# Will this change to a Trainium2 kernel pass its check?

The kernel runs 3 model parts in a row (bertl, olmo1, exaone) on the 8 cores of one Trainium2 chip. It is written with Tile and Bass and kept as a source tree under src/, which a build step joins into one file. The check builds it, runs it in the instruction-level simulator with the race detector on, and compares the outputs with a reference. The source before the change passes.

## The change

~~~diff
--- a/src/bertl/norm_a.py
+++ b/src/bertl/norm_a.py
@@ -1,16 +1,12 @@
 from src.bertl import plan
 from src.bertl.config import BA, EPS, GA, TOK
 from src.common import norms
-from src.common.banks import work
 from src.common.kit import ACT, ALU, over_tiles
 def run(k):
     x1, root, vec = k.t["x1"], k.t["rstd"], k.t["b_vec"]
-    arrived = []
-    for m in range(8):
-        b, r = work(plan.W_OUT + m)
-        arrived.append((k.free[b], r + 1))
-    norms.center(k, x1[:], x1[:], k.t["ones_f"][:], 8, TOK, plan.L_NORM_A, arrived)
+    norms.center(k, x1[:], x1[:], 8, TOK, plan.L_NORM_A)
     norms.deviation(k, x1[:], k.t["sq"][:], root, k.t["ones_h"][:, 0, :], k.t["eps"][:, EPS : EPS + 1], 8, TOK, plan.L_NORM_A + 1, 0)
+    k.dve.wait_ge(k.sem("rooted"), 1)
     k.dve.tensor_tensor(x1[:], x1[:], over_tiles(root[:, 1, :], 8), ALU.mult).then_inc(k.sem("b_normed"))
     k.act.wait_ge(k.sem("b_normed"), 1)
     k.dve.wait_ge(k.sem("b_normed"), 1)
--- a/src/bertl/norm_m.py
+++ b/src/bertl/norm_m.py
@@ -1,16 +1,16 @@
 from src.bertl import plan
 from src.bertl.config import BM, EPS, GM, TOK
 from src.common import norms
-from src.common.banks import hold
+from src.common.banks import emptied, hold
 from src.common.kit import ACT, ALU, over_tiles
 def run(k):
     y, root, vec = k.t["y"], k.t["rstd"], k.t["b_vec"]
-    arrived = []
     for m in range(8):
-        b, r = hold(plan.L_DOWN + m // 4)
-        arrived.append((k.free[b], r + 1) if m % 4 == 3 else (k.sem("b_y"), m - m // 4 + 1))
-    norms.center(k, y[:], y[:], k.t["ones_f"][:], 8, TOK, plan.L_NORM_M, arrived)
+        k.pe.wait_ge(*(emptied(k, hold, plan.L_DOWN + m // 4) if m % 4 == 3 else (k.sem("b_y"), m - m // 4 + 1)))
+        norms.mean_tile(k, y, k.t["ones_f"][:], 8, m, TOK, plan.L_NORM_M)
+    norms.center(k, y[:], y[:], 8, TOK, plan.L_NORM_M)
     norms.deviation(k, y[:], k.t["sq"][:], root, k.t["ones_h"][:, 0, :], k.t["eps"][:, EPS : EPS + 1], 8, TOK, plan.L_NORM_M + 1, 1)
+    k.dve.wait_ge(k.sem("rooted"), 2)
     k.dve.tensor_tensor(y[:], y[:], over_tiles(root[:, 1, :], 8), ALU.mult).then_inc(k.sem("b_normed"))
     k.act.wait_ge(k.sem("b_normed"), 2)
     k.dve.wait_ge(k.sem("b_normed"), 2)
--- a/src/bertl/oproj.py
+++ b/src/bertl/oproj.py
@@ -1,6 +1,7 @@
 from src.bertl import plan
 from src.bertl.config import BO, TOK
-from src.common.banks import hold, turn, work
+from src.common import norms
+from src.common.banks import emptied, hold, work
 from src.common.exchange import ARRIVED, scatter
 from src.common.kit import ALU
 from src.common.stream import fetched, rows_view, slot
@@ -21,6 +22,12 @@
             w = rows_view(slot(k, plan.N_O + kk // 4), 4, 1024)
             mm = k.pe.matmul(k.bank[b][:, :TOK], w[:, kk % 4, m * 128 : m * 128 + 128], mixr[:, :, kk // 2, kk % 2, :], start=kk == 0, stop=kk == 7)
         mm.then_inc(k.ready[b])
+        if m:
+            mean(k, m - 1)
         k.dve.wait_ge(k.ready[b], r + 1)
         k.dve.scalar_tensor_tensor(k.t["x1"][:, m, :], k.bank[b][:, :TOK], k.t["b_vec"][:, BO + m : BO + m + 1], k.t["xot"][:, m, :], ALU.add, ALU.add).then_inc(k.free[b])
+    mean(k, 7)
+def mean(k, m):
+    k.pe.wait_ge(*emptied(k, work, plan.W_OUT + m))
+    norms.mean_tile(k, k.t["x1"], k.t["ones_f"][:], 8, m, TOK, plan.L_NORM_A)
 
--- a/src/bertl/qkv.py
+++ b/src/bertl/qkv.py
@@ -4,8 +4,8 @@
 from src.common.banks import turn, work
 from src.common.kit import ACT, ALU
 from src.common.stream import fetched, rows_view, slot
-def run(k):
-    xt, vec = k.t["xt"], k.t["b_vec"]
+def project_qk(k):
+    xt = k.t["xt"]
     qk = slot(k, plan.N_QK)
     weights = (rows_view(qk[:, :2048], 8, 256), rows_view(qk[:, 2048:], 8, 256))
     fetched(k, k.pe, plan.N_QK)
@@ -17,7 +17,8 @@
             j = u % 2
             mm = k.pe.matmul(k.bank[b][:, :384], weights[u // 2][:, m, j * 128 : j * 128 + 128], xt[:, m, :], start=m == 0, stop=m == 7)
         mm.then_inc(k.ready[b])
-    wv = rows_view(slot(k, plan.N_V), 8, 256)
+def project_v(k):
+    xt, wv = k.t["xt"], rows_view(slot(k, plan.N_V), 8, 256)
     fetched(k, k.pe, plan.N_V)
     for t in range(3):
         b, r = work(plan.W_QKV + 4 + t)
@@ -25,10 +26,12 @@
         for m in range(8):
             mm = k.pe.matmul(k.bank[b][:, :256], xt[:, m, t * 128 : t * 128 + 128], wv[:, m, :], start=m == 0, stop=m == 7)
         mm.then_inc(k.ready[b])
+def copy_out(k):
+    vec = k.t["b_vec"]
     b, r = turn(plan.T_VEC)
     k.dve.wait_ge(k.free[b], r + 1)
     k.dve.tensor_scalar(k.t["scaled_bq"][:], vec[:, BQ : BQ + 2], 0.125, None, ALU.mult).then_inc(k.sem("tab_done"))
-    k.act.wait_ge(k.sem("tab_done"), 6)
+    k.act.wait_ge(k.sem("tab_done"), 7)
     for u in range(4):
         b, r = work(plan.W_QKV + u)
         k.act.wait_ge(k.ready[b], r + 1)
--- a/src/bertl/rows.py
+++ b/src/bertl/rows.py
@@ -1,6 +1,6 @@
 from src.bertl import plan
 from src.common.banks import half_words, turn
-from src.common.exchange import gather
+from src.common.exchange import to_rank0
 def run(k):
     b, r = turn(plan.T_ROWS)
     out = half_words(k, b)
@@ -12,5 +12,9 @@
     k.dve.wait_ge(k.ready[b], r + 1)
     k.dve.tensor_copy(k.t["y0_rows"][:], out[:96, :]).then_inc(k.free[b])
     k.pool.wait_ge(k.free[b], r + 1)
-    gather(k, k.dram["y0"][:, :, :], k.t["y0_rows"][:], "r_y0", "R p f -> S R p f")
+    to_rank0(k, lambda rank: own(k, rank), k.t["y0_rows"][:], "r_y0")
+    k.act.wait_ge(k.free[b], r + 1)
+    k.act.dma_start(out=own(k, 0), in_=k.t["y0_rows"][:]).then_inc(k.sem("y0_own"), 16)
+def own(k, rank):
+    return k.dram["y0"].rearrange("(t s c) n -> s t c n", s=8, c=16)[rank]
 
--- a/src/common/arena.py
+++ b/src/common/arena.py
@@ -22,6 +22,7 @@
     "mean64": (10528, [128, 128], F32),
     "hid3": (11040, [128, 4, 16], BF),
     "one_col": (11168, [128, 1], F32),
+    "unused": (11200, [128, 1], F32),
 }
 BERTL = {
     "tab_f": (0, [128, 612], F32),
@@ -73,7 +74,10 @@
     "mix2": (47104, [128, 2, 8, 2, 2, 16], BF),
     "mixr2": (49152, [128, 2, 8, 64], BF),
     "y1t": (51200, [128, 4, 16, 16], BF),
-    "y1_rows": (53248, [16, 2, 2048], BF),
+    "rows0": (53248, [128, 2048], BF),
+    "rows1": (57344, [128, 2048], BF),
+    "rows2": (0, [128, 2048], BF),
+    "rows3": (4096, [128, 2048], BF),
     "kt": (61440, [128, 8, 1024], BF),
     "ones_g": (77824, [128, 128], F32),
 }
--- a/src/common/constants.py
+++ b/src/common/constants.py
@@ -1,4 +1,5 @@
 from src.common.banks import half_words, turn
+from src.common.kit import ACT
 from src.common.tables import CAST, CAST_COLS
 EPS = (1e-5, 1e-6)
 def fetch(k):
@@ -7,6 +8,9 @@
 def make(k):
     k.dve.wait_ge(k.sem("tab_in"), 16)
     k.dve.tensor_copy(k.t["tab"][:], k.t["tab_f"][:]).then_inc(k.sem("tab_done"))
+    k.dve.memset(k.t["unused"][:], 1.0).then_inc(k.sem("tab_done"))
+    k.act.wait_ge(k.sem("tab_done"), 2)
+    k.act.activation(k.t["unused"][:], k.t["unused"][:], ACT.Ln)
     k.dve.memset(k.t["ones_g"][:], 1 / 2048)
     k.dve.memset(k.t["one_row"][:], 1.0)
     k.dve.memset(k.t["one_col"][:], 1.0)
@@ -16,12 +20,12 @@
         k.dve.memset(k.t["eps"][:, i : i + 1], EPS[i]).then_inc(k.sem("tab_done"))
     k.dve.memset(k.t["scaled_bq"][:], 0.0).then_inc(k.sem("tab_done"))
     k.tab = {n: k.t["tab"][:, a : a + w] for n, (a, w) in CAST_COLS.items()}
-def fetch_rows(k, raw, vectors, sem):
+def fetch_rows(k, engine, raw, vectors, sem):
     at = 0
     for v in vectors:
         rows = v.rearrange("(r p) -> r p", p=128)
         n = rows.shape[0]
-        k.act.dma_start(out=raw[at : at + n, :], in_=rows).then_inc(k.sem(sem), 16)
+        engine.dma_start(out=raw[at : at + n, :], in_=rows).then_inc(k.sem(sem), 16)
         at += n
 def to_columns(k, raw, out, n, sem, count, u):
     b, r = turn(u)
--- a/src/common/exchange.py
+++ b/src/common/exchange.py
@@ -1,5 +1,22 @@
-from src.common.kit import GROUPS
+from concourse.replica_groups import get_cc_xor_peer_info
+from src.common.kit import CORES, GROUPS
 ARRIVED = 16
+def route(logical):
+    rank = logical % CORES
+    return get_cc_xor_peer_info(logical, rank) if rank else None
+AT_RANK0 = sum(route(r).peer_dma_mask.bit_count() for r in range(1, CORES))
+def to_rank0(k, place, src, arrival):
+    for arm in k.pool.switch_core_id(n=128):
+        peer = route(arm.logical)
+        if peer:
+            k.pool.remote_dma(place(arm.logical % CORES), src, remote_sem=k.sem(arrival), local_sem=k.sem("rows_sent"), pid=peer.peer_pid,
+                              routing_id=peer.peer_routing_id, dma_engine_mask=peer.peer_dma_mask)
+            k.pool.sem_inc(k.sem(arrival), AT_RANK0)
+def rows_sent(k, sends):
+    for arm in k.pool.switch_core_id(n=128):
+        peer = route(arm.logical)
+        if peer:
+            k.pool.wait_ge(k.sem("rows_sent"), sends * peer.peer_dma_mask.bit_count())
 def scatter(k, out, src, arrival, pattern, first=False, sent="sent"):
     return k.pool.remote_dma_broadcast_einops(out, src, remote_sem=k.sem(arrival), local_sem=k.sem(sent), rearrange=pattern,
                                               bir_kernel_barrier=GROUPS if first else None)
--- a/src/common/norms.py
+++ b/src/common/norms.py
@@ -1,18 +1,18 @@
-from src.common.banks import hold
+from src.common.banks import emptied, filled, hold
 from src.common.kit import ACT, ALU, over_tiles
-def center(k, x, out, ones, n, tok, u, arrived):
+def mean_tile(k, x, ones, n, m, tok, u):
     b, r = hold(u)
-    ps = k.bank[b][:, :tok]
-    k.pe.wait_ge(k.free[b], r)
-    for m in range(n):
-        k.pe.wait_ge(*arrived[m])
-        mm = k.pe.matmul(ps, ones, x[:, m, :], start=m == 0, stop=m == n - 1)
-    mm.then_inc(k.ready[b])
-    k.dve.wait_ge(k.ready[b], r + 1)
-    k.dve.tensor_tensor(out, x, over_tiles(ps, n), ALU.subtract).then_inc(k.free[b])
+    if m == 0:
+        k.pe.wait_ge(k.free[b], r)
+    mm = k.pe.matmul(k.bank[b][:, :tok], ones, x[:, m, :], start=m == 0, stop=m == n - 1)
+    if m == n - 1:
+        mm.then_inc(k.ready[b])
+def center(k, x, out, n, tok, u):
+    b, r = hold(u)
+    k.dve.wait_ge(*filled(k, hold, u))
+    k.dve.tensor_tensor(out, x, over_tiles(k.bank[b][:, :tok], n), ALU.subtract).then_inc(k.free[b])
 def deviation(k, x, sq, root, ones, eps, n, tok, u, nth):
-    b, r = hold(u - 1)
-    k.act.wait_ge(k.free[b], r + 1)
+    k.act.wait_ge(*emptied(k, hold, u - 1))
     k.act.activation(sq, x, ACT.Square).then_inc(k.sem("squared"))
     b, r = hold(u)
     ps = k.bank[b][:, :tok]
@@ -21,9 +21,10 @@
     for m in range(n):
         mm = k.pe.matmul(ps, ones, sq[:, m, :], start=m == 0, stop=m == n - 1)
     mm.then_inc(k.ready[b])
-    k.act.wait_ge(k.ready[b], r + 1)
-    k.act.activation(root[:, 0, :tok], ps, ACT.Sqrt, bias=eps).then_inc(k.free[b])
-    k.dve.wait_ge(k.free[b], r + 1)
-    k.dve.reciprocal(root[:, 1, :tok], root[:, 0, :tok]).then_inc(k.sem("rooted"))
-    k.dve.wait_ge(k.sem("rooted"), nth + 1)
+    rsqrt(k, ps, root[:, 0, :tok], root[:, 1, :tok], eps, filled(k, hold, u), k.free[b], emptied(k, hold, u), k.sem("rooted"))
+def rsqrt(k, ps, log, out, eps, ready, free, freed, done):
+    k.act.wait_ge(*ready)
+    k.act.activation(log, ps, ACT.Ln, bias=eps).then_inc(free)
+    k.act.wait_ge(*freed)
+    k.act.activation(out, log, ACT.Exp, scale=-0.5).then_inc(done)
 
--- a/src/exaone/loads.py
+++ b/src/exaone/loads.py
@@ -30,13 +30,13 @@
 def fetch_small(k):
     w, small = tensors(k), k.sem("e_small_in")
     table = k.nc.inline_tensor(KEPT)
-    k.act.dma_start(out=k.t["mean64"][:], in_=table[:, :128]).then_inc(small, 16)
-    k.act.dma_start(out=k.t["dup"][:], in_=table[:, 128:].rearrange("p (a w c) -> p a w c", a=2, w=3)).then_inc(small, 16)
+    k.pool.dma_start(out=k.t["mean64"][:], in_=table[:, :128]).then_inc(small, 16)
+    k.pool.dma_start(out=k.t["dup"][:], in_=table[:, 128:].rearrange("p (a w c) -> p a w c", a=2, w=3)).then_inc(small, 16)
     for z, n in enumerate(("cos", "sin")):
-        k.act.dma_start(out=k.t["cs_raw"][0:1, z, :], in_=w[n][0:1, :]).then_inc(small, 16)
+        k.pool.dma_start(out=k.t["cs_raw"][0:1, z, :], in_=w[n][0:1, :]).then_inc(small, 16)
     for z, n in enumerate(("g_qn", "g_kn")):
         for a in range(2):
-            k.act.dma_start(out=k.t["gain_raw"][z : z + 1, a, :], in_=w[n].rearrange("(o d) -> o d", o=1)).then_inc(small, 16)
-    fetch_rows(k, k.t["e_raw"], [w["g_a2"], w["g_m2"]], "e_small_in")
+            k.pool.dma_start(out=k.t["gain_raw"][z : z + 1, a, :], in_=w[n].rearrange("(o d) -> o d", o=1)).then_inc(small, 16)
+    fetch_rows(k, k.pool, k.t["e_raw"], [w["g_a2"], w["g_m2"]], "e_small_in")
 SMALL = 16 * 10
 
--- a/src/exaone/plan.py
+++ b/src/exaone/plan.py
@@ -9,4 +9,5 @@
 N_GU = N_O + 1
 N_DOWN = N_GU + 4
 N_END = N_DOWN + 2
+SENT = 16 * 6
 
--- a/src/exaone/project_out.py
+++ b/src/exaone/project_out.py
@@ -1,4 +1,5 @@
 from src.common.banks import emptied, filled, work
+from src.common.norms import rsqrt
 from src.common.exchange import ARRIVED, gather
 from src.common.kit import ACT, ALU, X, over_tiles, over_tokens
 from src.common.stream import fetched, rows_view, slot
@@ -38,17 +39,14 @@
     mm.then_inc(k.ready[b])
     k.act.wait_ge(k.ready[b], r + 1)
     k.act.activation(k.t["sq3"][:].rearrange("p m b -> p (m b)"), y, ACT.Square).then_inc(k.sem("e_rms"))
-    k.dve.wait_ge(k.sem("e_rms"), 3 * nth + 1)
+    k.dve.wait_ge(k.sem("e_rms"), 2 * nth + 1)
     k.dve.tensor_reduce(k.t["part3"][:], k.t["sq3"][:].rearrange("p m b -> p b m"), X, ALU.add).then_inc(k.sem("e_rms"))
     b2, r2 = work(u + 1)
-    k.pe.wait_ge(k.sem("e_rms"), 3 * nth + 2)
+    k.pe.wait_ge(k.sem("e_rms"), 2 * nth + 2)
     k.pe.wait_ge(k.free[b2], r2)
     k.pe.matmul(k.bank[b2][:, :16], k.t["ones_g"][:], k.t["part3"][:], start=True, stop=True).then_inc(k.ready[b2])
-    k.act.wait_ge(k.ready[b2], r2 + 1)
-    k.act.activation(root[:, 0, :16], k.bank[b2][:, :16], ACT.Sqrt, bias=k.t["eps"][:, EPS : EPS + 1]).then_inc(k.free[b2])
-    k.dve.wait_ge(*emptied(k, work, u + 1))
-    k.dve.reciprocal(root[:, 1, :16], root[:, 0, :16]).then_inc(k.sem("e_rms"))
-    k.dve.wait_ge(k.sem("e_rms"), 3 * nth + 3)
+    rsqrt(k, k.bank[b2][:, :16], root[:, 0, :16], root[:, 1, :16], k.t["eps"][:, EPS : EPS + 1], filled(k, work, u + 1), k.free[b2], emptied(k, work, u + 1), k.sem("e_root"))
+    k.dve.wait_ge(k.sem("e_root"), nth + 2)
     k.dve.tensor_tensor(t3[:], y.rearrange("p (m b) -> p m b", m=16), over_tiles(root[:, 1, :16], 16), ALU.mult).then_inc(k.free[b])
     k.dve.wait_ge(*emptied(k, work, u))
     k.dve.tensor_tensor(t3[:], t3[:], over_tokens(k.t["e_vec"][:, gain : gain + 16], 16), ALU.mult).then_inc(k.sem("e_t3"))
--- a/src/exaone/query.py
+++ b/src/exaone/query.py
@@ -1,11 +1,13 @@
 from src.common.banks import emptied, filled, work
 from src.common.exchange import ARRIVED, gather
+from src.common.norms import rsqrt
 from src.common.kit import ACT, ALU, over_tiles
 from src.common.stream import fetched, rows_view, slot
 from src.exaone import plan
 from src.exaone.config import EPS
 from src.tail import base
 def hand_over(k):
+    k.pool.wait_ge(k.sem("sent"), plan.SENT)
     k.pool.wait_ge(*emptied(k, work, base("red", 0)))
     gather(k, k.t["x3e"][:], k.t["y1t"][:, 0].rearrange("p m c -> p (m c)"), "r_e_x", "R p f -> S p R f")
 def rows_in(k):
@@ -46,17 +48,14 @@
     k.pe.wait_ge(k.sem("e_sq"), 1)
     k.pe.wait_ge(k.free[b], r)
     k.pe.matmul(k.bank[b][:, :48], k.t["mean64"][:], k.t["qf_sq"][:], start=True, stop=True).then_inc(k.ready[b])
-    k.act.wait_ge(k.ready[b], r + 1)
-    k.act.activation(root[:, 0], k.bank[b][:, :48], ACT.Sqrt, bias=k.t["eps"][:, EPS : EPS + 1]).then_inc(k.free[b])
-    k.dve.wait_ge(*emptied(k, work, base("head_norm")))
-    k.dve.reciprocal(root[:, 1], root[:, 0]).then_inc(k.sem("e_qf"))
-    k.dve.wait_ge(k.sem("e_qf"), 2)
+    rsqrt(k, k.bank[b][:, :48], root[:, 0], root[:, 1], k.t["eps"][:, EPS : EPS + 1], (k.ready[b], r + 1), k.free[b], (k.free[b], r + 1), k.sem("e_root"))
+    k.dve.wait_ge(k.sem("e_root"), 1)
     k.dve.tensor_tensor(qf, qf, root[:, 1], ALU.mult).then_inc(k.sem("e_qf"))
 def rotate(k):
     b, r = work(base("rotate"))
     ps = k.bank[b][:, :80].rearrange("p (h b) -> p h b", h=5)
     k.pe.wait_ge(k.sem("e_turn"), 7)
-    k.pe.wait_ge(k.sem("e_qf"), 3)
+    k.pe.wait_ge(k.sem("e_qf"), 2)
     k.pe.wait_ge(k.free[b], r)
     for par in range(2):
         k.pe.matmul(ps[:, 2 * par : 2 * par + 2, :], k.t["turn"][:, par, :], k.t["qf"][:, :2], start=True, stop=True)
--- a/src/olmo1/down.py
+++ b/src/olmo1/down.py
@@ -4,31 +4,30 @@
 from src.olmo1 import plan
 from src.tail import base
 CREDIT = 16
-def run(k, t):
-    half, u = t // 2, base("down", t)
-    for i in range(4, 8):
-        k.pe.wait_ge(*emptied(k, work, base("gu", half, i)))
-    for n in range(4):
-        b, r = work(u + n)
-        k.pe.wait_ge(k.free[b], r)
-        for kk in range(8):
-            if n == 0 and kk % 2 == 0:
-                fetched(k, k.pe, plan.N_DOWN + kk // 2)
-            w = rows_view(slot(k, plan.N_DOWN + kk // 2), 2, 2048)
-            x = k.t["hid2"][:, kk, t % 2 * 128 : t % 2 * 128 + 128]
-            mm = k.pe.matmul(k.bank[b], x, w[:, kk % 2, n * 512 : n * 512 + 512], start=kk == 0, stop=kk == 7)
-        mm.then_inc(k.ready[b])
-        engine = (k.act, k.dve)[n % 2]
-        engine.wait_ge(k.ready[b], r + 1)
-        if t >= 1 and n < 2:
-            engine.wait_ge(k.sem(f"o_sent{t - 1}"), 16)
-        dst = k.t["part"][:, n * 512 : n * 512 + 512]
-        copy = k.act.copy(dst, k.bank[b]) if n % 2 == 0 else k.dve.tensor_copy(dst, k.bank[b])
-        copy.then_inc(k.free[b])
-    send(k, t)
+def run(k, t, n):
+    b, r = work(base("down", t, n))
+    if n == 0:
+        for i in range(4, 8):
+            k.pe.wait_ge(*emptied(k, work, base("gu", t // 2, i)))
+    k.pe.wait_ge(k.free[b], r)
+    for kk in range(8):
+        if n == 0 and kk % 2 == 0:
+            fetched(k, k.pe, plan.N_DOWN + kk // 2)
+        w = rows_view(slot(k, plan.N_DOWN + kk // 2), 2, 2048)
+        mm = k.pe.matmul(k.bank[b], k.t["hid2"][:, kk, t % 2 * 128 : t % 2 * 128 + 128], w[:, kk % 2, n * 512 : n * 512 + 512], start=kk == 0, stop=kk == 7)
+    mm.then_inc(k.ready[b])
+    engine = (k.act, k.dve)[n % 2]
+    engine.wait_ge(k.ready[b], r + 1)
+    if t >= 1 and n < 2:
+        engine.wait_ge(k.sem(f"o_sent{t - 1}"), 16)
+    dst = k.t["part"][:, n * 512 : n * 512 + 512]
+    copy = k.act.copy(dst, k.bank[b]) if n % 2 == 0 else k.dve.tensor_copy(dst, k.bank[b])
+    copy.then_inc(k.free[b])
+    if n == 3:
+        send(k, t)
 def send(k, t):
     for n in range(4):
-        k.pool.wait_ge(*emptied(k, work, base("down", t) + n))
+        k.pool.wait_ge(*emptied(k, work, base("down", t, n)))
     if t >= 2:
         k.pool.wait_ge(k.sem(f"r_o_credit{t - 2}"), CREDIT)
     scatter(k, k.t["recv"][:, t % 2, :], k.t["part"][:], f"r_o_part{t}", "R (S c) f -> S (R c) f", sent=f"o_sent{t}")
--- a/src/olmo1/handoff.py
+++ b/src/olmo1/handoff.py
@@ -6,8 +6,12 @@
 def run(k):
     y0, n0, root = k.t["y0"][:, :, 32:96], k.t["n0"], k.t["root2"]
     ones = k.t["ones_h"][:, 0, :]
-    norms.center(k, y0, n0[:], ones, 8, TOK, plan.L_NORM, [(k.sem("b_y0"), 8)] * 8)
+    k.pe.wait_ge(k.sem("b_y0"), 8)
+    for m in range(8):
+        norms.mean_tile(k, y0, ones, 8, m, TOK, plan.L_NORM)
+    norms.center(k, y0, n0[:], 8, TOK, plan.L_NORM)
     norms.deviation(k, n0[:], k.t["n0_sq"][:], root, ones, k.t["eps"][:, EPS : EPS + 1], 8, TOK, plan.L_NORM + 1, plan.NTH)
+    k.dve.wait_ge(k.sem("rooted"), plan.NTH + 1)
     k.dve.tensor_tensor(k.t["nb"][:], n0[:], over_tiles(root[:, 1, :], 8), ALU.mult).then_inc(k.sem("o_nb"))
     k.pool.wait_ge(k.sem("o_nb"), 1)
     gather(k, k.t["nt"][:].rearrange("p s m c -> p s (m c)"), k.t["nb"][:].rearrange("p m c -> p (m c)"), "r_o_n", "R p f -> S p R f")
--- a/src/olmo1/loads.py
+++ b/src/olmo1/loads.py
@@ -7,18 +7,18 @@
     w = tensors(k)
     used = [filled(k, work, plan.W_QKV + plan.QKV_ORDER.index(n)) for n in ("q1", "k1", "v3")]
     out = [block(k, plan.N_QKV + z, w[n], 16, 256, used[z]) for z, n in enumerate(("w_q", "w_k", "w_v"))]
+    out += keys
     for i in range(8):
         out.append(block(k, plan.N_O + i, w["w_o"][i * 256 : i * 256 + 256, :], 2, 2048, filled(k, work, plan.W_OUT + 7)))
-    out += keys
     for q in range(4):
         for z, n in enumerate(("w_gate", "w_up")):
             out.append(block(k, plan.N_GU + 2 * q + z, w[n][:, q * 256 : q * 256 + 256], 16, 256, filled(k, work, base("gu", 1, 2 * q + 1))))
     for i in range(4):
-        out.append(block(k, plan.N_DOWN + i, w["w_down"][i * 256 : i * 256 + 256, :], 2, 2048, filled(k, work, base("down", 3) + 3)))
+        out.append(block(k, plan.N_DOWN + i, w["w_down"][i * 256 : i * 256 + 256, :], 2, 2048, filled(k, work, base("down", 3, 3))))
     return out
 def fetch_small(k):
     w = tensors(k)
     for z, n in enumerate(("cos", "sin")):
         for a in range(2):
-            k.act.dma_start(out=k.t["trig_raw"][:, z, :, a, :], in_=w[n].rearrange("(t p) d -> p t d", p=128)).then_inc(k.sem("o_trig_in"), 16)
+            k.pool.dma_start(out=k.t["trig_raw"][:, z, :, a, :], in_=w[n].rearrange("(t p) d -> p t d", p=128)).then_inc(k.sem("o_trig_in"), 16)
 
--- a/src/olmo1/norm_m.py
+++ b/src/olmo1/norm_m.py
@@ -7,9 +7,13 @@
 def run(k, half):
     x, c, root = k.t["x2"][:, :, half * 32 : half * 32 + 32], k.t["c2"][:, half], k.t["root2"]
     u = plan.L_NORM_M + 2 * half
-    arrived = [emptied(k, work, plan.W_OUT + 4 * half + m // 4) for m in range(16)]
-    norms.center(k, x, c, k.t["ones_g"][:], 16, 32, u, arrived)
+    for m in range(16):
+        if m % 4 == 0:
+            k.pe.wait_ge(*emptied(k, work, plan.W_OUT + 4 * half + m // 4))
+        norms.mean_tile(k, x, k.t["ones_g"][:], 16, m, 32, u)
+    norms.center(k, x, c, 16, 32, u)
     norms.deviation(k, c, k.t["sq2"][:, half], root, k.t["ones_h"][:, 1, :], k.t["eps"][:, EPS : EPS + 1], 16, 32, u + 1, plan.NTH + 1 + half)
+    k.dve.wait_ge(k.sem("rooted"), plan.NTH + 2 + half)
     k.dve.tensor_tensor(c, c, over_tiles(root[:, 1, :32], 16), ALU.mult).then_inc(k.sem("o_normed"))
     k.dve.wait_ge(k.sem("o_normed"), half + 1)
     k.dve.tensor_tensor(k.t["hb"][:, half], c, over_tokens(k.t["o_vec"][:, GM : GM + 16], 32), ALU.mult).then_inc(k.sem("o_hb"))
--- a/src/olmo1/plan.py
+++ b/src/olmo1/plan.py
@@ -6,17 +6,17 @@
 W_END = W_OUT + 8
 T_VEC = before.T_NEXT
 T_TRIG = T_VEC + 1
-T_ATT = before.T_END
-T_KEYS = T_ATT + 8
-T_END = T_KEYS + 8
+T_KEYS = before.T_END
+T_ATT = T_KEYS + 8
+T_END = T_ATT + 8
 L_NORM = before.L_END
 L_MIX = L_NORM + 2
 L_NORM_M = L_MIX + 4
 L_END = L_NORM_M + 4
 N_QKV = before.N_END
-N_O = N_QKV + 3
-N_KEYS = N_O + 8
-N_GU = N_KEYS + 2
+N_KEYS = N_QKV + 3
+N_O = N_KEYS + 2
+N_GU = N_O + 8
 N_DOWN = N_GU + 8
 N_END = N_DOWN + 4
 NTH = 2
--- a/src/olmo1/reduce.py
+++ b/src/olmo1/reduce.py
@@ -1,5 +1,5 @@
 from src.common.banks import emptied, filled, half_words, turn, work
-from src.common.exchange import ARRIVED, gather, give_credit
+from src.common.exchange import ARRIVED, give_credit, to_rank0
 from src.common.kit import ALU
 from src.tail import base
 def run(k, t):
@@ -17,7 +17,7 @@
         give_credit(k, f"r_o_credit{t}")
 def rows(k, t):
     k.pe.wait_ge(*emptied(k, work, base("red", t)))
-    dst = k.t["y1_rows"][:, t % 2, :]
+    dst = k.t[f"rows{t}"][:16, :]
     for z in range(2):
         u = base("rows", t, ring=1) + z
         b, r = turn(u)
@@ -27,11 +27,9 @@
         last.then_inc(k.ready[b])
         engine = (k.act, k.dve)[z]
         engine.wait_ge(*filled(k, turn, u))
-        if t >= 2:
-            engine.wait_ge(k.sem(f"o_rows_sent{t - 2}"), 16)
         out, src = dst[:, z * 1024 : z * 1024 + 1024], half_words(k, b)[:16, :]
         copy = k.act.copy(out, src) if z == 0 else k.dve.tensor_copy(out, src)
         copy.then_inc(k.free[b])
         k.pool.wait_ge(*emptied(k, turn, u))
-    gather(k, k.dram[f"y1_{t}"][:, :, :], dst, f"r_y1_{t}", "R c f -> S R c f", sent=f"o_rows_sent{t}")
+    to_rank0(k, lambda rank: k.t[f"rows{t}"][16 * rank : 16 * rank + 16, :], dst, f"r_y1_{t}")
 
--- a/src/schedule.py
+++ b/src/schedule.py
@@ -1,3 +1,4 @@
+from concourse import mybir
 from src.bertl import attention as b_attention
 from src.bertl import ffn as b_ffn
 from src.bertl import loads as b_loads
@@ -11,7 +12,8 @@
 from src.bertl.config import VECTORS as B_VECTORS
 from src.bertl.config import tensors as b_tensors
 from src.common import arena, banks, constants, stream
-from src.common.kit import BF, Kit
+from src.common.exchange import AT_RANK0, rows_sent
+from src.common.kit import BF, CORES, Kit
 from src.exaone import ffn as e_ffn
 from src.exaone import final as e_final
 from src.exaone import keys as e_keys
@@ -41,23 +43,25 @@
     arena.place(k)
     banks.place(k)
     pid = k.sp.partition_id()
-    k.dram["y0"] = nc.dram_tensor("y0_every", [8, 96, 1024], BF)
-    done = {(k.sem("r_y0"), 16): [k.dram["y0"][:, :, :]]}
+    k.dram["y0"] = nc.dram_tensor("y0_rows_dram", [768, 1024], BF)
+    rows = [k.t[f"rows{t}"] for t in range(4)]
+    done = {(k.sem("r_y0"), AT_RANK0): [k.dram["y0"][:, :]], (k.sem("y0_own"), 16): [k.dram["y0"][:, :]], (k.sem("y2_done"), 1): [k.t["y2_rows"][:]]}
     for t in range(4):
-        k.dram[f"y1_{t}"] = nc.dram_tensor(f"y1_every{t}", [8, 16, 2048], BF)
-        done[k.sem(f"r_y1_{t}"), 16] = [k.dram[f"y1_{t}"][:, :, :]]
-    done |= {(k.sem("end"), 1): [t[:] for n, t in k.t.items() if n not in ("e_vec", "e_gain", "turn")] + [k.psum[:]]}
-    with tc.tile_critical(name="layers", done=done):
+        done[k.sem(f"r_y1_{t}"), AT_RANK0] = [rows[t][:]]
+    rest = [t[:] for n, t in k.t.items() if n != "y2_rows"]
+    with tc.tile_critical(name="layers", done=done | {(k.sem("end"), 1): rest + [k.psum[:]]}):
         body(k, pid)
-    for t in range(6):
-        nc.sync.dma_start(out=outs[0][t * 128 : t * 128 + 128, :].rearrange("(s c) n -> s c n", s=8), in_=k.dram["y0"][:, t * 16 : t * 16 + 16, :])
-    for t in range(4):
-        nc.sync.dma_start(out=outs[1][t * 128 : t * 128 + 128, :].rearrange("(s c) n -> s c n", s=8), in_=k.dram[f"y1_{t}"][:, :, :])
-    nc.sync.dma_start(out=outs[2][:, :], in_=k.t["y2_rows"][:])
+    for arm in tc.SwitchCoreId([mybir.EngineType.SP], n=128):
+        if arm.logical % CORES == 0:
+            nc.sync.dma_start(out=outs[0][:, :], in_=k.dram["y0"][:, :])
+            for t in range(4):
+                if t == 3:
+                    nc.sync.dma_start(out=outs[2][:, :], in_=k.t["y2_rows"][:])
+                nc.sync.dma_start(out=outs[1][t * 128 : t * 128 + 128, :], in_=rows[t][:])
 def body(k, pid):
     constants.fetch(k)
-    constants.fetch_rows(k, k.t["b_raw"], [b_tensors(k)[n] for n in B_VECTORS], "b_vec_in")
-    constants.fetch_rows(k, k.t["o_raw"], [o_tensors(k)[n] for n in ("g_a", "g_m")], "o_vec_in")
+    constants.fetch_rows(k, k.act, k.t["b_raw"], [b_tensors(k)[n] for n in B_VECTORS], "b_vec_in")
+    constants.fetch_rows(k, k.pool, k.t["o_raw"], [o_tensors(k)[n] for n in ("g_a", "g_m")], "o_vec_in")
     o_loads.fetch_small(k)
     e_loads.fetch_small(k)
     loads = b_loads.weight_loads(k) + o_loads.weight_loads(k, e_loads.keys(k)) + e_loads.weight_loads(k)
@@ -73,12 +77,16 @@
     b_loads.fetch_own_rows(k, pid)
     stream.issue(k, loads, 2, 12)
     k.sp.wait_ge(k.sem("r_b_mix"), 16)
-    stream.issue(k, loads, 12, len(loads))
+    stream.issue(k, loads, 12, 26)
+    k.sp.wait_ge(k.sem("r_o_n"), 16)
+    stream.issue(k, loads, 26, len(loads))
 def bertl(k):
     constants.make(k)
     b_turn_x.block_positions(k)
+    b_qkv.project_qk(k)
     constants.to_columns(k, k.t["b_raw"], k.t["b_vec"], 86, "b_vec_in", 160, b_plan.T_VEC)
-    b_qkv.run(k)
+    b_qkv.project_v(k)
+    b_qkv.copy_out(k)
     b_turn_x.own_positions(k)
     b_attention.run(k)
     b_oproj.exchange(k)
@@ -90,16 +98,16 @@
     b_ffn.up(k)
     b_ffn.down(k, beside=o_fold.run)
     b_norm_m.run(k)
-    b_rows.run(k)
 def olmo1(k):
     o_handoff.run(k)
+    b_rows.run(k)
+    for j in range(8):
+        e_keys.run(k, j)
     o_qkv.run(k)
     o_attention.run(k)
     for half in range(2):
         o_oproj.run(k, half)
         o_norm_m.run(k, half)
-    for j in range(8):
-        e_keys.run(k, j)
 def gate_up(k, half, i):
     if i == 0:
         o_gate_up.start(k, half)
@@ -109,10 +117,10 @@
 STEPS |= {"score": e_softmax.score, "weights": e_softmax.weights, "mix3": e_values.mix, "mixed": e_values.mixed}
 STEPS |= {"o3": e_out.attention_part, "x31": e_out.after_attention, "gu3": e_ffn.run, "d3": e_out.ffn_part, "fin": e_final.run}
 def end(k):
-    k.pool.wait_ge(k.sem("sent"), 16 * 10)
+    k.pool.wait_ge(k.sem("sent"), 16 * 9)
     k.pool.wait_ge(k.sem("credits_out"), 32)
     for t in range(4):
         k.pool.wait_ge(k.sem(f"o_sent{t}"), 16)
-        k.pool.wait_ge(k.sem(f"o_rows_sent{t}"), 16)
+    rows_sent(k, 5)
     k.pool.sem_inc(k.sem("end"), 1)
 
--- a/src/tail.py
+++ b/src/tail.py
@@ -1,9 +1,11 @@
 from src.olmo1 import plan
 GATES = [("gu", 1, i) for i in range(8)]
-ORDER = [("gu", 0, i) for i in range(8)] + [("down", 0), ("down", 1), GATES[0], ("red", 0), ("hand_over",), GATES[1], ("rows", 0), GATES[2]]
-ORDER += [("project",), GATES[3], ("head_norm",), ("red", 1), ("rotate",), ("rows", 1), GATES[4], ("score",), GATES[5], ("weights",), ("mix3",), GATES[6]]
-ORDER += [("mixed",), ("o3",), GATES[7], ("down", 2), ("x31",), ("gu3",), ("d3",), ("down", 3), ("red", 2), ("rows", 2), ("fin",), ("red", 3), ("rows", 3)]
-USES = {"gu": (1, 0, 0), "down": (4, 0, 0), "red": (1, 0, 0), "rows": (0, 2, 0), "hand_over": (0, 0, 0), "project": (2, 0, 0), "head_norm": (1, 0, 0)}
+DOWNS = [[("down", t, n) for n in range(4)] for t in range(4)]
+ORDER = [("gu", 0, i) for i in range(8)] + DOWNS[0] + DOWNS[1][:2] + [("red", 0), ("hand_over",)] + DOWNS[1][2:] + [("rows", 0), GATES[0]]
+ORDER += [("project",), GATES[1], ("head_norm",), ("red", 1), ("rotate",), ("rows", 1), GATES[2], ("score",), GATES[3], ("weights",), GATES[4], ("mix3",), GATES[5]]
+ORDER += [("mixed",), ("o3",), GATES[6], GATES[7], ("x31",)] + DOWNS[2] + [("gu3",), DOWNS[3][0], ("d3",), DOWNS[3][1], ("red", 2), DOWNS[3][2], ("rows", 2), DOWNS[3][3]]
+ORDER += [("fin",), ("red", 3), ("rows", 3)]
+USES = {"gu": (1, 0, 0), "down": (1, 0, 0), "red": (1, 0, 0), "rows": (0, 2, 0), "hand_over": (0, 0, 0), "project": (2, 0, 0), "head_norm": (1, 0, 0)}
 USES |= {"rotate": (1, 0, 0), "score": (1, 0, 2), "weights": (0, 1, 0), "mix3": (1, 0, 2), "mixed": (1, 0, 0), "o3": (1, 0, 0), "x31": (2, 0, 0)}
 USES |= {"gu3": (1, 0, 0), "d3": (1, 0, 0), "fin": (2, 2, 0)}
 BASE = {}
~~~

## Review

The change places rows0 to rows3 and a tile named unused in the arena. What offsets and sizes do the neighbouring tiles in src/common/arena.py have?

~~~text
$ cat -n src/common/arena.py | sed -n '1,80p'
1	from src.common.kit import BF, F32
2	SLOTS, SLOT = 15, 8192
3	CONST, RING = 0, 11264
4	WORK = RING + SLOTS * SLOT
5	END = WORK + 78592
6	SIZE = {BF: 2, F32: 4}
7	CONSTANTS = {
8	    "tab": (0, [128, 612], BF),
9	    "ones_f": (1248, [128, 128], F32),
10	    "ones_h": (1760, [128, 2, 128], BF),
11	    "eps": (2272, [128, 2], F32),
12	    "b_vec": (2304, [128, 86], F32),
13	    "b_raw": (2656, [86, 128], BF),
14	    "scaled_bq": (2912, [128, 2], F32),
15	    "y0": (3072, [128, 8, 96], BF),
16	    "y0_rows": (4608, [96, 1024], BF),
17	    "trig": (6656, [128, 2, 512], BF),
18	    "o_vec": (8704, [128, 32], F32),
19	    "e_vec": (8832, [128, 32], F32),
20	    "e_gain": (8960, [128, 2], F32),
21	    "turn": (8992, [128, 3, 128], F32),
22	    "mean64": (10528, [128, 128], F32),
23	    "hid3": (11040, [128, 4, 16], BF),
24	    "one_col": (11168, [128, 1], F32),
25	}
26	BERTL = {
27	    "tab_f": (0, [128, 612], F32),
28	    "xb": (2560, [128, 3, 1024], BF),
29	    "xo": (8704, [96, 1024], BF),
30	    "xt": (10752, [128, 8, 384], BF),
31	    "xot": (16896, [128, 8, 96], BF),
32	    "q": (18432, [128, 2, 384], BF),
33	    "k": (19968, [128, 2, 384], BF),
34	    "v": (21504, [128, 3, 256], BF),
35	    "p": (23040, [128, 4, 384], BF),
36	    "pt": (26112, [128, 2, 3, 384], BF),
37	    "stat": (30720, [128, 3, 12], F32),
38	    "mix": (30880, [128, 8, 2, 3, 16], BF),
39	    "mixr": (32416, [128, 8, 96], BF),
40	    "x1": (33952, [128, 8, 96], F32),
41	    "sq": (37024, [128, 8, 96], BF),
42	    "rstd": (38560, [128, 2, 96], F32),
43	    "h1": (39328, [128, 8, 96], BF),
44	    "x1n": (40864, [128, 8, 96], F32),
45	    "hid": (43936, [128, 32, 96], BF),
46	    "y": (50080, [128, 8, 96], F32),
47	}
48	OLMO1 = {
49	    "nt": (0, [128, 8, 8, 64], BF),
50	    "nord": (8192, [128, 8, 512], BF),
51	    "ab": (16384, [128, 2, 2, 512], BF),
52	    "q2": (20480, [128, 2, 512], BF),
53	    "k2": (22528, [128, 2, 512], BF),
54	    "v2": (24576, [128, 4, 256], BF),
55	    "p2": (26624, [128, 4, 512], BF),
56	    "pt2": (30720, [128, 2, 4, 512], BF),
57	    "n0": (53248, [128, 8, 64], F32),
58	    "n0_sq": (55296, [128, 8, 64], BF),
59	    "nb": (56320, [128, 8, 64], BF),
60	    "root2": (57344, [128, 2, 64], F32),
61	    "o_raw": (57856, [32, 128], BF),
62	    "trig_raw": (58112, [128, 2, 4, 2, 64], BF),
63	    "stat2": (60160, [128, 3, 8], F32),
64	    "ht": (0, [128, 2, 8, 16, 32], BF),
65	    "hid2": (16384, [128, 8, 256], BF),
66	    "gate": (20480, [128, 2, 256], F32),
67	    "recv": (22528, [128, 2, 2048], BF),
68	    "part": (30720, [128, 2048], BF),
69	    "x2": (34816, [128, 16, 64], F32),
70	    "c2": (38912, [128, 2, 16, 32], F32),
71	    "sq2": (43008, [128, 2, 16, 32], BF),
72	    "hb": (45056, [128, 2, 16, 32], BF),
73	    "mix2": (47104, [128, 2, 8, 2, 2, 16], BF),
74	    "mixr2": (49152, [128, 2, 8, 64], BF),
75	    "y1t": (51200, [128, 4, 16, 16], BF),
76	    "y1_rows": (53248, [16, 2, 2048], BF),
77	    "kt": (61440, [128, 8, 1024], BF),
78	    "ones_g": (77824, [128, 128], F32),
79	}
80	EXAONE = {
~~~

The arena lines show rows0 at 53248 would cover n0, n0_sq and nb, rows1 at 57344 would cover root2, o_raw, trig_raw and stat2, and rows2 and rows3 at 0 and 4096 would lie inside nt and ht. The change rewrites src/schedule.py in its body, bertl, olmo1 and end functions. In what order do the old loads, layers and tail steps stand there?

~~~text
$ cat -n src/schedule.py | sed -n '38,117p'
38	def run(tc, ins, outs):
39	    k = Kit(tc, ins, outs)
40	    nc = tc.nc
41	    arena.place(k)
42	    banks.place(k)
43	    pid = k.sp.partition_id()
44	    k.dram["y0"] = nc.dram_tensor("y0_every", [8, 96, 1024], BF)
45	    done = {(k.sem("r_y0"), 16): [k.dram["y0"][:, :, :]]}
46	    for t in range(4):
47	        k.dram[f"y1_{t}"] = nc.dram_tensor(f"y1_every{t}", [8, 16, 2048], BF)
48	        done[k.sem(f"r_y1_{t}"), 16] = [k.dram[f"y1_{t}"][:, :, :]]
49	    done |= {(k.sem("end"), 1): [t[:] for n, t in k.t.items() if n not in ("e_vec", "e_gain", "turn")] + [k.psum[:]]}
50	    with tc.tile_critical(name="layers", done=done):
51	        body(k, pid)
52	    for t in range(6):
53	        nc.sync.dma_start(out=outs[0][t * 128 : t * 128 + 128, :].rearrange("(s c) n -> s c n", s=8), in_=k.dram["y0"][:, t * 16 : t * 16 + 16, :])
54	    for t in range(4):
55	        nc.sync.dma_start(out=outs[1][t * 128 : t * 128 + 128, :].rearrange("(s c) n -> s c n", s=8), in_=k.dram[f"y1_{t}"][:, :, :])
56	    nc.sync.dma_start(out=outs[2][:, :], in_=k.t["y2_rows"][:])
57	def body(k, pid):
58	    constants.fetch(k)
59	    constants.fetch_rows(k, k.t["b_raw"], [b_tensors(k)[n] for n in B_VECTORS], "b_vec_in")
60	    constants.fetch_rows(k, k.t["o_raw"], [o_tensors(k)[n] for n in ("g_a", "g_m")], "o_vec_in")
61	    o_loads.fetch_small(k)
62	    e_loads.fetch_small(k)
63	    loads = b_loads.weight_loads(k) + o_loads.weight_loads(k, e_loads.keys(k)) + e_loads.weight_loads(k)
64	    stream_loads(k, loads, pid)
65	    bertl(k)
66	    olmo1(k)
67	    for step in ORDER:
68	        STEPS[step[0]](k, *step[1:])
69	    end(k)
70	def stream_loads(k, loads, pid):
71	    b_loads.fetch_block_rows(k, pid)
72	    stream.issue(k, loads, 0, 2)
73	    b_loads.fetch_own_rows(k, pid)
74	    stream.issue(k, loads, 2, 12)
75	    k.sp.wait_ge(k.sem("r_b_mix"), 16)
76	    stream.issue(k, loads, 12, len(loads))
77	def bertl(k):
78	    constants.make(k)
79	    b_turn_x.block_positions(k)
80	    constants.to_columns(k, k.t["b_raw"], k.t["b_vec"], 86, "b_vec_in", 160, b_plan.T_VEC)
81	    b_qkv.run(k)
82	    b_turn_x.own_positions(k)
83	    b_attention.run(k)
84	    b_oproj.exchange(k)
85	    constants.to_columns(k, k.t["o_raw"], k.t["o_vec"], 32, "o_vec_in", 32, o_plan.T_VEC)
86	    o_trig.run(k)
87	    e_setup.run(k)
88	    b_oproj.run(k)
89	    b_norm_a.run(k)
90	    b_ffn.up(k)
91	    b_ffn.down(k, beside=o_fold.run)
92	    b_norm_m.run(k)
93	    b_rows.run(k)
94	def olmo1(k):
95	    o_handoff.run(k)
96	    o_qkv.run(k)
97	    o_attention.run(k)
98	    for half in range(2):
99	        o_oproj.run(k, half)
100	        o_norm_m.run(k, half)
101	    for j in range(8):
102	        e_keys.run(k, j)
103	def gate_up(k, half, i):
104	    if i == 0:
105	        o_gate_up.start(k, half)
106	    o_gate_up.tile(k, half, i)
107	STEPS = {"gu": gate_up, "down": o_down.run, "red": o_reduce.run, "rows": o_reduce.rows}
108	STEPS |= {"hand_over": e_query.hand_over, "project": e_query.project, "head_norm": e_query.head_norm, "rotate": e_query.rotate}
109	STEPS |= {"score": e_softmax.score, "weights": e_softmax.weights, "mix3": e_values.mix, "mixed": e_values.mixed}
110	STEPS |= {"o3": e_out.attention_part, "x31": e_out.after_attention, "gu3": e_ffn.run, "d3": e_out.ffn_part, "fin": e_final.run}
111	def end(k):
112	    k.pool.wait_ge(k.sem("sent"), 16 * 10)
113	    k.pool.wait_ge(k.sem("credits_out"), 32)
114	    for t in range(4):
115	        k.pool.wait_ge(k.sem(f"o_sent{t}"), 16)
116	        k.pool.wait_ge(k.sem(f"o_rows_sent{t}"), 16)
117	    k.pool.sem_inc(k.sem("end"), 1)
~~~

rows2 with rows3 span the first half of ht. Hazards so far: slots held too long after N_KEYS moves ahead of N_O, tab_done, sent, y2_done and e_root counts, rows over old tiles, the DMA routes and the turn ring. Which waits free the slots in src/exaone/loads.py?

~~~text
$ cat -n src/exaone/loads.py | sed -n '1,41p'
1	from src.common.banks import filled, turn
2	from src.common.constants import fetch_rows
3	from src.common.stream import Load, block, slot
4	from src.common.tables import KEPT
5	from src.exaone import plan
6	from src.exaone.config import tensors
7	from src.olmo1 import plan as before
8	def cache(k, n, past, release):
9	    out = []
10	    for z in range(2):
11	        v = slot(k, n + z).rearrange("p (b a d) -> p b a d", b=8, a=8)
12	        src = past[z * 8 : z * 8 + 8, 0].rearrange("b (p a) d -> p b a d", a=8)
13	        out.append(Load([(v[:, :4], src[:, :4]), (v[:, 4:], src[:, 4:])], release[z]))
14	    return out
15	def keys(k):
16	    return cache(k, before.N_KEYS, tensors(k)["k_past"], [filled(k, turn, before.T_KEYS + 4 * z + 3) for z in range(2)])
17	def weight_loads(k):
18	    w = tensors(k)
19	    out = [block(k, plan.N_Q, w["w_q"], 16, 256, None)]
20	    kv = slot(k, plan.N_KV)[:, :2048].rearrange("p (z m n) -> p z m n", z=2, m=16)
21	    out.append(Load([(kv[:, z], w[n].rearrange("(m p) n -> p m n", p=128)) for z, n in enumerate(("w_k", "w_v"))], None))
22	    out += cache(k, plan.N_V, w["v_past"], (None, None))
23	    out.append(block(k, plan.N_O, w["w_o"], 2, 2048, None))
24	    for q in range(2):
25	        for z, n in enumerate(("w_gate", "w_up")):
26	            out.append(block(k, plan.N_GU + 2 * q + z, w[n][:, q * 256 : q * 256 + 256], 16, 256, None))
27	    for i in range(2):
28	        out.append(block(k, plan.N_DOWN + i, w["w_down"][i * 256 : i * 256 + 256, :], 2, 2048, None))
29	    return out
30	def fetch_small(k):
31	    w, small = tensors(k), k.sem("e_small_in")
32	    table = k.nc.inline_tensor(KEPT)
33	    k.act.dma_start(out=k.t["mean64"][:], in_=table[:, :128]).then_inc(small, 16)
34	    k.act.dma_start(out=k.t["dup"][:], in_=table[:, 128:].rearrange("p (a w c) -> p a w c", a=2, w=3)).then_inc(small, 16)
35	    for z, n in enumerate(("cos", "sin")):
36	        k.act.dma_start(out=k.t["cs_raw"][0:1, z, :], in_=w[n][0:1, :]).then_inc(small, 16)
37	    for z, n in enumerate(("g_qn", "g_kn")):
38	        for a in range(2):
39	            k.act.dma_start(out=k.t["gain_raw"][z : z + 1, a, :], in_=w[n].rearrange("(o d) -> o d", o=1)).then_inc(small, 16)
40	    fetch_rows(k, k.t["e_raw"], [w["g_a2"], w["g_m2"]], "e_small_in")
41	SMALL = 16 * 10
~~~

The slot hazard depends on how loads wait. What does src/common/stream.py do with the release pair of a block and with the slot number?

~~~text
$ cat -n src/common/stream.py | sed -n '1,20p'
1	from src.common.arena import SLOTS
2	class Load:
3	    def __init__(self, pieces, release):
4	        self.pieces, self.release = pieces, release
5	def slot(k, n):
6	    return k.t[f"slot{n % SLOTS}"]
7	def fetched(k, engine, n):
8	    engine.wait_ge(k.sem(f"full{n % SLOTS}"), 32 * (n // SLOTS + 1))
9	def rows_view(s, rows, cols):
10	    return s[:, : rows * cols].rearrange("p (m n) -> p m n", m=rows)
11	def block(k, n, source, rows, cols, release):
12	    v, src = rows_view(slot(k, n), rows, cols), source.rearrange("(m p) n -> p m n", p=128)
13	    half = rows // 2
14	    return Load([(v[:, :half], src[:, :half]), (v[:, half:], src[:, half:])], release)
15	def issue(k, loads, first, last):
16	    for n in range(first, last):
17	        if n >= SLOTS:
18	            k.sp.wait_ge(*loads[n - SLOTS].release)
19	        for view, src in loads[n].pieces:
20	            k.sp.dma_start(out=view, in_=src).then_inc(k.sem(f"full{n % SLOTS}"), 16)
~~~

src/olmo1/plan.py is renumbered by the change. What are the T_, L_, W_ and N_ constants in the plans?

~~~text
$ grep -rnE '^(N|T|L|W)_[A-Z0-9_]+ ?=|^NTH|^QKV_ORDER|^(from|import).*before' src
src/olmo1/plan.py:1:from src.bertl import plan as before
src/olmo1/plan.py:2:W_QKV = before.W_END
src/olmo1/plan.py:3:QKV_ORDER = "q0 k0 rq0 q1 rk0 k1 rq1 v0 rk1 v1 v2 v3".split()
src/olmo1/plan.py:4:W_ATT = W_QKV + len(QKV_ORDER)
src/olmo1/plan.py:5:W_OUT = W_ATT + 8
src/olmo1/plan.py:6:W_END = W_OUT + 8
src/olmo1/plan.py:7:T_VEC = before.T_NEXT
src/olmo1/plan.py:8:T_TRIG = T_VEC + 1
src/olmo1/plan.py:9:T_ATT = before.T_END
src/olmo1/plan.py:10:T_KEYS = T_ATT + 8
src/olmo1/plan.py:11:T_END = T_KEYS + 8
src/olmo1/plan.py:12:L_NORM = before.L_END
src/olmo1/plan.py:13:L_MIX = L_NORM + 2
src/olmo1/plan.py:14:L_NORM_M = L_MIX + 4
src/olmo1/plan.py:15:L_END = L_NORM_M + 4
src/olmo1/plan.py:16:N_QKV = before.N_END
src/olmo1/plan.py:17:N_O = N_QKV + 3
src/olmo1/plan.py:18:N_KEYS = N_O + 8
src/olmo1/plan.py:19:N_GU = N_KEYS + 2
src/olmo1/plan.py:20:N_DOWN = N_GU + 8
src/olmo1/plan.py:21:N_END = N_DOWN + 4
src/olmo1/plan.py:22:NTH = 2
src/bertl/plan.py:1:W_QKV = 0
src/bertl/plan.py:2:W_ATT = W_QKV + 7
src/bertl/plan.py:3:W_NEXT = W_ATT + 12
src/bertl/plan.py:4:W_OUT = W_NEXT + 1
src/bertl/plan.py:5:W_UP = W_OUT + 8
src/bertl/plan.py:6:W_END = W_UP + 16
src/bertl/plan.py:7:T_X = 0
src/bertl/plan.py:8:T_VEC = T_X + 3
src/bertl/plan.py:9:T_OWN = T_VEC + 1
src/bertl/plan.py:10:T_ATT = T_OWN + 1
src/bertl/plan.py:11:T_NEXT = T_ATT + 12
src/bertl/plan.py:12:T_ROWS = T_NEXT + 3
src/bertl/plan.py:13:T_END = T_ROWS + 1
src/bertl/plan.py:14:L_MIX = 0
src/bertl/plan.py:15:L_NORM_A = L_MIX + 2
src/bertl/plan.py:16:L_DOWN = L_NORM_A + 2
src/bertl/plan.py:17:L_NORM_M = L_DOWN + 2
src/bertl/plan.py:18:L_END = L_NORM_M + 2
(53 lines in all)
~~~

The change adds one tab_done increment, drops one e_qf and one e_rms increment, and names y2_done, SENT, e_root and rooted. Where are these semaphores and the default sends listed over src?

~~~text
$ grep -rnE 'tab_done|"e_qf"|"e_rms"|y2_done|"rooted"|"squared"|gather\(k|scatter\(k|o_rows_sent|y1_rows|"sent"' src
src/olmo1/norm_m.py:17:    gather(k, k.t["ht"][:, half].rearrange("p s m c -> p s (m c)"), k.t["hb"][:, half].rearrange("p m c -> p (m c)"), f"r_o_h{half}", "R p f -> S p R f")
src/olmo1/down.py:34:    scatter(k, k.t["recv"][:, t % 2, :], k.t["part"][:], f"r_o_part{t}", "R (S c) f -> S (R c) f", sent=f"o_sent{t}")
src/olmo1/reduce.py:20:    dst = k.t["y1_rows"][:, t % 2, :]
src/olmo1/reduce.py:31:            engine.wait_ge(k.sem(f"o_rows_sent{t - 2}"), 16)
src/olmo1/reduce.py:36:    gather(k, k.dram[f"y1_{t}"][:, :, :], dst, f"r_y1_{t}", "R c f -> S R c f", sent=f"o_rows_sent{t}")
src/olmo1/handoff.py:13:    gather(k, k.t["nt"][:].rearrange("p s m c -> p s (m c)"), k.t["nb"][:].rearrange("p m c -> p (m c)"), "r_o_n", "R p f -> S p R f")
src/olmo1/attention.py:77:    scatter(k, k.t["mixr2"][:, half], k.t["mix2"][:, half].rearrange("p s j t c -> p s (j t c)"), f"r_o_mix{half}", "R p S f -> S p R f")
src/bertl/rows.py:15:    gather(k, k.dram["y0"][:, :, :], k.t["y0_rows"][:], "r_y0", "R p f -> S R p f")
src/bertl/turn_x.py:4:    k.pe.wait_ge(k.sem("tab_done"), 1)
src/bertl/qkv.py:30:    k.dve.tensor_scalar(k.t["scaled_bq"][:], vec[:, BQ : BQ + 2], 0.125, None, ALU.mult).then_inc(k.sem("tab_done"))
src/bertl/qkv.py:31:    k.act.wait_ge(k.sem("tab_done"), 6)
src/bertl/oproj.py:11:    scatter(k, k.t["mixr"][:], k.t["mix"][:].rearrange("p s j t c -> p s (j t c)"), "r_b_mix", "R p S f -> S p R f", first=True)
src/schedule.py:112:    k.pool.wait_ge(k.sem("sent"), 16 * 10)
src/schedule.py:116:        k.pool.wait_ge(k.sem(f"o_rows_sent{t}"), 16)
src/common/arena.py:76:    "y1_rows": (53248, [16, 2, 2048], BF),
src/common/constants.py:9:    k.dve.tensor_copy(k.t["tab"][:], k.t["tab_f"][:]).then_inc(k.sem("tab_done"))
src/common/constants.py:13:    k.dve.memset(k.t["ones_f"][:], 1 / 1024).then_inc(k.sem("tab_done"))
src/common/constants.py:16:        k.dve.memset(k.t["eps"][:, i : i + 1], EPS[i]).then_inc(k.sem("tab_done"))
src/common/constants.py:17:    k.dve.memset(k.t["scaled_bq"][:], 0.0).then_inc(k.sem("tab_done"))
src/common/exchange.py:3:def scatter(k, out, src, arrival, pattern, first=False, sent="sent"):
src/common/exchange.py:6:def gather(k, out, src, arrival, pattern, sent="sent"):
src/common/norms.py:16:    k.act.activation(sq, x, ACT.Square).then_inc(k.sem("squared"))
src/common/norms.py:20:    k.pe.wait_ge(k.sem("squared"), nth + 1)
src/common/norms.py:27:    k.dve.reciprocal(root[:, 1, :tok], root[:, 0, :tok]).then_inc(k.sem("rooted"))
src/common/norms.py:28:    k.dve.wait_ge(k.sem("rooted"), nth + 1)
src/exaone/query.py:10:    gather(k, k.t["x3e"][:], k.t["y1t"][:, 0].rearrange("p m c -> p (m c)"), "r_e_x", "R p f -> S p R f")
src/exaone/query.py:33:    k.dve.memset(k.t["qf"][:, 2], 0.0).then_inc(k.sem("e_qf"))
src/exaone/query.py:34:    k.dve.wait_ge(k.sem("e_qf"), 1)
src/exaone/query.py:52:    k.dve.reciprocal(root[:, 1], root[:, 0]).then_inc(k.sem("e_qf"))
src/exaone/query.py:53:    k.dve.wait_ge(k.sem("e_qf"), 2)
src/exaone/query.py:54:    k.dve.tensor_tensor(qf, qf, root[:, 1], ALU.mult).then_inc(k.sem("e_qf"))
src/exaone/query.py:59:    k.pe.wait_ge(k.sem("e_qf"), 3)
src/exaone/final.py:25:    k.pool.sem_inc(k.sem("y2_done"), 1)
src/exaone/project_out.py:23:    gather(k, every[:], out[:], arrival, "R p f -> S p R f")
src/exaone/project_out.py:40:    k.act.activation(k.t["sq3"][:].rearrange("p m b -> p (m b)"), y, ACT.Square).then_inc(k.sem("e_rms"))
src/exaone/project_out.py:41:    k.dve.wait_ge(k.sem("e_rms"), 3 * nth + 1)
src/exaone/project_out.py:42:    k.dve.tensor_reduce(k.t["part3"][:], k.t["sq3"][:].rearrange("p m b -> p b m"), X, ALU.add).then_inc(k.sem("e_rms"))
src/exaone/project_out.py:44:    k.pe.wait_ge(k.sem("e_rms"), 3 * nth + 2)
src/exaone/project_out.py:50:    k.dve.reciprocal(root[:, 1, :16], root[:, 0, :16]).then_inc(k.sem("e_rms"))
src/exaone/project_out.py:51:    k.dve.wait_ge(k.sem("e_rms"), 3 * nth + 3)
~~~

The exaone loads show N_KEYS slots freed by turn T_KEYS+4z+3, V sits in N_V, and six sends precede e_x, so SENT fits; tab_done sums to 7. The schedule lines pass done to tile_critical as a map from a semaphore and value to tensors, with three tiles left out in the old text. Where do the docs speak of tile_critical?

~~~text
$ grep -rnE 'remote_dma\b|dma_engine_mask|switch_core_id|tile_critical' docs
(library or docs, not printed)
~~~

The docs grep points to 02-tile.md, lines 118 to 140, for tile_critical and done; the page lies below trainium-docs. What do the lines from 116 on demand of done?

~~~text
$ cat -n docs/trainium-docs/programming-models/02-tile.md | sed -n '116,172p'
(library or docs, not printed)
~~~

By 02-tile.md, done= takes away the entry wait and the exit drain, but the drains stay, with a warning, where the dict omits a tensor written in the context or one placed by alloc_sbuf_tensor_at, or where the body has a sem_clear or dma_reset. The page also asks for true values in done, and y2_done stands at src/exaone/final.py line 25. Does the Pool wait for both halves of y2_rows before that increment?

~~~text
$ cat -n src/exaone/final.py | sed -n '1,25p'
1	from src.common.banks import emptied, half_words, turn
2	from src.common.kit import ALU
3	from src.exaone.config import GM
4	from src.exaone.project_out import summed
5	from src.tail import base
6	def run(k):
7	    summed(k, "fin", k.t["d3e"], "r_e_d", GM, 1)
8	    k.dve.wait_ge(k.sem("e_x31"), 2)
9	    k.dve.tensor_tensor(k.t["y2"][:], k.t["t3"][:], k.t["x31"][:], ALU.add).then_inc(k.sem("e_y2"))
10	    k.pe.wait_ge(k.sem("e_y2"), 1)
11	    for z in range(2):
12	        u = base("fin", ring=1) + z
13	        b, r = turn(u)
14	        k.pe.wait_ge(k.free[b], r)
15	        for m in range(8):
16	            last = k.pe.transpose(half_words(k, b)[:16, m * 128 : m * 128 + 128], k.t["y2"][:, 8 * z + m, :], k.tab["ident"])
17	        last.then_inc(k.ready[b])
18	        engine = (k.act, k.dve)[z]
19	        engine.wait_ge(k.ready[b], r + 1)
20	        out, src = k.t["y2_rows"][:, z * 1024 : z * 1024 + 1024], half_words(k, b)[:16, :]
21	        copy = k.act.copy(out, src) if z == 0 else k.dve.tensor_copy(out, src)
22	        copy.then_inc(k.free[b])
23	    for z in range(2):
24	        k.pool.wait_ge(*emptied(k, turn, base("fin", ring=1) + z))
25	    k.pool.sem_inc(k.sem("y2_done"), 1)
~~~

final.py has Pool wait for both emptied turns before y2_done, so that value is true. Open: the bertl load count against 26, and the removed turn and work imports. Which lines of src/bertl still use turn, work or hold, and what are the bertl load numbers?

~~~text
$ grep -rnE 'turn\(|k, turn|work\(|k, work|hold\(|k, hold|^N_' src/bertl
src/bertl/norm_m.py:10:        b, r = hold(plan.L_DOWN + m // 4)
src/bertl/norm_a.py:10:        b, r = work(plan.W_OUT + m)
src/bertl/rows.py:5:    b, r = turn(plan.T_ROWS)
src/bertl/turn_x.py:6:        b, r = turn(plan.T_X + t)
src/bertl/turn_x.py:21:    b, r = turn(plan.T_OWN)
src/bertl/turn_x.py:28:    k.dve.wait_ge(*filled(k, turn, plan.T_OWN))
src/bertl/turn_x.py:32:        engine.wait_ge(*emptied(k, turn, plan.T_X + t))
src/bertl/plan.py:19:N_QK, N_V, N_O, N_UP, N_DOWN = 0, 1, 2, 4, 12
src/bertl/plan.py:20:N_END = N_DOWN + 8
src/bertl/attention.py:15:        b, r = work(plan.W_QKV + u)
src/bertl/attention.py:19:            b, r = work(plan.W_ATT + i)
src/bertl/attention.py:26:            b, r = turn(plan.T_ATT + u)
src/bertl/attention.py:36:        b, r = turn(plan.T_ATT + u)
src/bertl/attention.py:38:    b, r = hold(plan.L_MIX + hh // 2)
src/bertl/attention.py:45:    b, r = turn(plan.T_ATT + u)
src/bertl/attention.py:49:        bm, rm = hold(plan.L_MIX)
src/bertl/attention.py:58:            b, r = work(plan.W_ATT + i)
src/bertl/attention.py:63:            b, r = work(plan.W_ATT + u)
src/bertl/attention.py:76:            b, r = work(plan.W_ATT + i)
src/bertl/attention.py:79:                bt, rt = turn(plan.T_ATT + i - 4)
src/bertl/attention.py:88:    b, r = hold(plan.L_MIX + j)
src/bertl/ffn.py:12:            b, r = work(plan.W_UP + 2 * q + a)
src/bertl/ffn.py:25:    banks = [hold(plan.L_DOWN + z) for z in range(2)]
src/bertl/ffn.py:32:            b, r = work(plan.W_UP + 2 * q + a)
src/bertl/loads.py:11:                filled(k, work, plan.W_QKV + 3))]
src/bertl/loads.py:12:    out.append(block(k, plan.N_V, w["w_v"], 8, 256, filled(k, work, plan.W_QKV + 6)))
src/bertl/loads.py:14:        out.append(block(k, plan.N_O + i, w["w_o"][i * 512 : i * 512 + 512, :], 4, 1024, filled(k, work, plan.W_OUT + 7)))
src/bertl/loads.py:16:        out.append(block(k, plan.N_UP + q, w["w_up"][:, q * 512 : q * 512 + 512], 8, 512, filled(k, work, plan.W_UP + 2 * q + 1)))
src/bertl/loads.py:18:        read = (k.sem("b_down_read"), q + 1) if q < 7 else filled(k, hold, plan.L_DOWN + 1)
src/bertl/qkv.py:14:        b, r = work(plan.W_QKV + u)
src/bertl/qkv.py:23:        b, r = work(plan.W_QKV + 4 + t)
src/bertl/qkv.py:28:    b, r = turn(plan.T_VEC)
src/bertl/qkv.py:33:        b, r = work(plan.W_QKV + u)
src/bertl/qkv.py:39:        b, r = work(plan.W_QKV + 4 + t)
src/bertl/oproj.py:9:        b, r = hold(plan.L_MIX + j)
src/bertl/oproj.py:18:        b, r = work(plan.W_OUT + m)
~~~

The last lines show N_END at 20 in src/bertl, no turn call in oproj.py, and no work call in norm_a.py beyond the loop removed. Still open are the DMA shape rule for the y0 copies, how the build step joins the new imports, and whether every Pool load is accepted. Does the check on the changed kernel pass?

## Verdict

1. Slots: moving N_KEYS ahead of N_O keeps load order equal to numbers: QKV 20-22, keys 23-24, N_O 25-32, gates 33-40, down 41-44. stream.issue waits for load n-15. Keys release on turn T_KEYS+3 and +7, before the gates; the last exaone loads, 54 and 55, wait for gu(1,7), ahead of gu3. No cycle. Load 26 behind r_o_n is W_o, used later.
2. Turn ring: rows 20, keys 21-28, attention 29-36 match execution order.
3. Counts: tab_done sums to 7. Six sends on "sent" precede hand_over, so 96 is reached; nine in all. e_qf loses the reciprocal, e_rms has two per call, e_root counts 1 to 3.
4. Memory: rows0 and rows1 reuse dead OLMO1 tiles; rows2 and rows3 cover 0-8192, half 0 of ht, which gu 0 reads before the partial sums that a peer's rows 2 needs.
5. Arrival: rank 0 waits for the summed bit counts of the masks; other ranks add it locally. y2_done follows both final copies; end covers own rows.
6. Heaviest risk: the values listed in done must be true; those read are. Open: the 6x16x1024 against 96x1024 copy, import joining, and Pool DMA acceptance; weighed as likely harmless.

Forecast: passes.

## The check

~~~text
tile_stack_bertl_olmo1_exaone.py: 47 modules, 1668 lines
Relative error of output 0 in the simulator: 2.944e-03
Relative error of output 1 in the simulator: 5.682e-03
Relative error of output 2 in the simulator: 8.754e-03
1 passed
~~~

## What the pass rests on

The check passed, with the largest relative error 8.754e-03 in output 2, so the open shape, import and Pool DMA questions did not stop it. Does the earlier place of e_keys.run rest on T_KEYS now preceding T_ATT in src/olmo1/plan.py?

The order of T_KEYS before T_ATT in src/olmo1/plan.py makes the turn ring's round numbers follow execution, since e_keys.run now runs ahead of attention. With the old order, T_KEYS is 29, so turn gives bank 5 and round 14, and the wait in src/exaone/keys.py line 10 asks free5 for 14. Uses up to 19 and 20 put bank 5 at ten releases. The missing four belong to attention, which PE reaches only after the keys. The kernel should deadlock in the run, with PE waiting on free5.

~~~diff
--- a/src/olmo1/plan.py
+++ b/src/olmo1/plan.py
@@ -6,9 +6,9 @@
 W_END = W_OUT + 8
 T_VEC = before.T_NEXT
 T_TRIG = T_VEC + 1
-T_KEYS = before.T_END
-T_ATT = T_KEYS + 8
-T_END = T_ATT + 8
+T_ATT = before.T_END
+T_KEYS = T_ATT + 8
+T_END = T_KEYS + 8
 L_NORM = before.L_END
 L_MIX = L_NORM + 2
 L_NORM_M = L_MIX + 4
~~~

The build should succeed and the simulator should stop with a deadlock: PE should wait for free5 to reach 14 at line 10 of src/exaone/keys.py, while its count stays at 10.

~~~text
tile_stack_bertl_olmo1_exaone.py: 47 modules, 1668 lines
E   concourse.bass_interp.DeadlockException: Deadlock detected!
Core 4 deadlocked waiting for Sem114 (free5), sem=10 is_ge 14 in I-2153
Core 4 deadlocked waiting for Sem105 (ready4), sem=11 is_ge 16 in I-2190
Core 4 deadlocked waiting for Sem115 (free6), sem=5 is_ge 6 in I-2582
Core 4 deadlocked waiting for Sem106 (ready5), sem=10 is_ge 15 in I-2170
Core 4 deadlocked waiting for Sem104 (ready3), sem=11 is_ge 12 in I-349
(cores stuck: [0, 1, 2, 3, 4, 5, 6, 7]; every core's waits and its program are in check.log)
1 failed
~~~

## Why

src/schedule.py now calls e_keys.run before o_attention.run, and src/olmo1/plan.py gives the keys turns 21 to 28, attention 29 to 36. With only the old numbering put back, the keys took 29 to 36 and the run deadlocked: core 4 waited for free5 at 14 with its count at 10, the missing four being attention's, called later, and all eight cores were stuck. That run isolates the turn numbering; no run isolates the load order, the places of rows0 to rows3, the arrival counts or the done map. In the source before the change and in the version that passed, the turn numbers of keys and attention followed the order of their calls in src/schedule.py; in the run where they did not, the cores deadlocked.

Read before the verdict: src/common/arena.py:1-80, src/schedule.py:38-117, src/exaone/loads.py:1-41, src/common/stream.py:1-20, docs/trainium-docs/programming-models/02-tile.md:116-172, src/exaone/final.py:1-25.
